# Will this change to a Trainium2 kernel pass its check?

The kernel runs 3 model parts in a row (pythia, gemma, granited) on the 8 cores of one Trainium2 chip. It is written with Tile and Bass and kept as a source tree under src/, which a build step joins into one file. The check builds it, runs it in the instruction-level simulator with the race detector on, and compares the outputs with a reference. The source before the change passes.

## The change

~~~diff
--- a/src/common/stream.py
+++ b/src/common/stream.py
@@ -17,20 +17,20 @@
         self.ring.rotate(-n)
         return lanes
     @contextmanager
-    def section(self, name, before_dma=lambda: None):
+    def section(self, name):
         done = {}
         with self.tc.tile_critical(name=name, done=done) as section:
-            yield Section(self, done, section, before_dma)
+            yield Section(self, done, section)
         self.seen.append(section)
-    def follow(self, owner, loads, holds=None):
-        return LoadList(self, owner, loads, holds)
+    def follow(self, owner, loads):
+        return LoadList(self, owner, loads)
     def load(self, queue, out, in_):
         self.seen.append(queue.dma_start(out=out, in_=in_).ins)
     def hold_section(self, section, inst, why):
         behind(self.tc, section, inst.ins, why)
 class Section:
-    def __init__(self, stream, done, critical, before_dma):
-        self.stream, self.done, self.critical, self.before_dma = stream, done, critical, before_dma
+    def __init__(self, stream, done, critical):
+        self.stream, self.done, self.critical = stream, done, critical
         self.count, self.paced, self.turn = {}, None, 0
     def issue(self, load):
         sp, last = self.stream.nc.sync, {}
@@ -44,7 +44,6 @@
             if load.pace:
                 lane = self.paced[self.turn % load.pace]
                 self.turn += 1
-            self.before_dma()
             if load.pace and lane in self.count:
                 sp.wait_ge(lane, self.count[lane])
             sp.dma_start(out=out, in_=in_).then_inc(lane, 16)
@@ -53,35 +52,30 @@
             self.done.setdefault((lane, count), []).extend(load.tiles)
         return last
 class LoadList:
-    def __init__(self, stream, owner, loads, holds):
-        self.stream, self.owner, self.loads, self.holds = stream, owner, iter(loads), holds or {}
-        self.signals = stream.tc.alloc_semaphore(f"{owner}_signals") if holds else None
-        self.tiles, self.last_dma = {}, {}
-        self.queued = self.issued = self.given = self.newest_used = 0
+    def __init__(self, stream, owner, loads):
+        self.stream, self.owner, self.loads = stream, owner, iter(loads)
+        self.tiles, self.bursts = {}, 0
+        self.signals, self.given = None, 0
+    def issue(self, name, loads, signals=0):
+        with self.stream.section(f"{self.owner}_{name}") as section:
+            if signals:
+                self.stream.nc.sync.wait_ge(self.signals, signals)
+            for load in loads:
+                section.issue(load)
+        self.tiles.update((load.key, load.tiles[0]) for load in loads)
+        return section.critical
     def until(self, key):
         loads = []
         while not loads or loads[-1].key != key:
-            load = next(self.loads)
-            loads.append(load)
-            self.queued += len(load.moves)
-            self.tiles[load.key], self.last_dma[load.key] = load.tiles[0], self.queued - 1
-        name = key if isinstance(key, str) else "_".join(map(str, key))
-        with self.stream.section(f"{self.owner}_{name}", self.hold_next) as section:
-            for load in loads:
-                section.issue(load)
-        return section.critical
-    def __getitem__(self, key):
-        self.newest_used = max(self.newest_used, self.last_dma[key])
-        return self.tiles[key]
-    def hold_next(self):
-        if self.issued in self.holds:
-            self.stream.nc.sync.wait_ge(self.signals, self.holds[self.issued])
-        self.issued += 1
+            loads.append(next(self.loads))
+        return self.issue(key if isinstance(key, str) else "_".join(map(str, key)), loads)
+    def burst(self, n):
+        self.bursts += 1
+        self.issue(f"burst{self.bursts}", [next(self.loads) for _ in range(n)], self.given)
     def signal(self, engine):
-        if not self.holds:
-            return
+        self.signals = self.signals or self.stream.tc.alloc_semaphore(f"{self.owner}_signals")
         engine.nop().then_inc(self.signals, 1)
         self.given += 1
-        for dma, signals in self.holds.items():
-            assert signals != self.given or dma > self.newest_used, (dma, signals)
+    def __getitem__(self, key):
+        return self.tiles[key]
 
--- a/src/gemma/plan.py
+++ b/src/gemma/plan.py
@@ -13,7 +13,7 @@
     "kv_all": area(161.5, 4, "p_out", "g_mid"),
     "x_rows": area(165.5, 2.25, "p_out", "g_mid"),
     "tables": area(167.75, 4, "p_out", "g_mid"),
-    "sums": area(171.75, 2.75, "p_out", "r0d"),
+    "sums": area(171.75, 2.75, "p_out", "r2b"),
     "w_gu0": area(0, 27, "g_attn", "g_mid"),
     "recv_o": area(27, 18, "g_attn", "g_mid"),
     "part_o": area(45, 9, "g_attn", "g_mid"),
@@ -25,24 +25,24 @@
     "act": area(145.5, 2, "g_attn", "g_up"),
     "a_work": area(174.5, 14, "g_attn", "g_mid"),
     "q_work": area(188.5, 8.5, "g_attn", "g_mid"),
-    "small": area(198.5, 8.25, "g_attn", "r0d"),
-    "hid0": area(152.5, 4.5, "g_mid", "r0a"),
-    "hid1": area(157, 4.5, "g_mid", "r0c"),
+    "small": area(198.5, 8.25, "g_attn", "r2b"),
+    "hid0": area(152.5, 4.5, "g_mid", "r0b"),
+    "hid1": area(157, 4.5, "g_mid", "r1d"),
     "w_gu1": area(77.5, 27, "g_up"),
     "w_gu2": area(27, 27, "g_up"),
-    "w_down0": area(0, 13.5, "g_up", "r0c"),
-    "w_down1": area(13.5, 13.5, "g_up", "r0c"),
-    "w_down2": area(104.5, 13.5, "g_up", "r0c"),
-    "recv": area(54, 18, "g_down", "r0d"),
-    "part": area(27, 9, "g_down", "r0d"),
-    "o_mine": area(169.5, 2.25, "g_down", "r0d"),
-    "work": area(144.5, 3, "g_down", "r0d"),
+    "w_down0": area(0, 13.5, "g_up", "r1d"),
+    "w_down1": area(13.5, 13.5, "g_up", "r1d"),
+    "w_down2": area(104.5, 13.5, "g_up", "r1d"),
+    "recv": area(54, 18, "g_down", "r2b"),
+    "part": area(27, 9, "g_down", "r2b"),
+    "o_mine": area(169.5, 2.25, "g_down", "r2b"),
+    "work": area(144.5, 3, "g_down", "r2b"),
     "acc": banks(0, 4, "p_out", "g_down"),
     "turned": banks(4, 2, "p_out", "g_down"),
     "short": banks(6, 2, "p_out", "g_down"),
-    "acc_beside": banks(0, 2, "r0a", "r0d"),
-    "turned_beside": banks(2, 1, "r0a", "r0d"),
-    "short_beside": banks(3, 1, "r0a", "r0d"),
+    "acc_beside": banks(0, 2, "r0a", "r2b"),
+    "turned_beside": banks(2, 1, "r0a", "r2b"),
+    "short_beside": banks(3, 1, "r0a", "r2b"),
 }
 SCRATCH = {
     "q_work": {"junk": 1, "by_cos": 1, "by_sin": 1, "rotated": 4},
--- a/src/gemma/stage_down.py
+++ b/src/gemma/stage_down.py
@@ -50,7 +50,7 @@
     L.exchange.settle()
     L.open_window("end", first.tile)
     L.y = [first] + [Output(L, L.t[f"recv{c}"]) for c in range(NCH - 1)]
-SCRIPT = "D00 D01 D02 X00 D03 D04 D05 X01 D06 D07 X02 D10 D11 D12 X10 D13 S0 D14 N0 F0"
+SCRIPT = "D00 D01 D02 X00 D03 D04 D05 X01 D06 D07 X02 D10 D11 D12 X10 S0 D13 N0 F0"
 def table(L):
     step = lambda do: lambda *numbers: do(L, *numbers)
     return {
--- a/src/granited/layer.py
+++ b/src/granited/layer.py
@@ -2,18 +2,17 @@
 from src.common.names import ALU, F32, P
 from src.common.program import Layer
 from src.granited.config import B
-from src.granited.loads import HOLDS, LAST_OF, all_loads
+from src.granited.loads import all_loads
 from src.granited.plan import WINDOWS
 from src.granited.tables import Tables
 class Granited(Layer):
     def __init__(self, program):
         super().__init__(program, "granited", WINDOWS)
-        self.beside = "_beside"
     def psum(self):
-        return self.ring("products" + self.beside, [P, 512], F32)
+        return self.ring("products", [P, 512], F32)
     def gather(self, name, src, key=None, pattern=GATHER):
-        window = self.first if name in WINDOWS["first"].buffers else self.rest
-        window.gather(self.t[name][:], src, pattern, key)
+        window = next(w for w, spec in WINDOWS.items() if name in spec.buffers)
+        getattr(self, window).gather(self.t[name][:], src, pattern, key)
         return self.t[name]
     def source(self, tag, shape, dtype, align=32):
         self.exchange.settle_key(tag)
@@ -21,14 +20,11 @@
     def weight(self, l, tag, slot):
         n = {"q": 4, "v": 8, "o": 8, "d": 2}[tag]
         return self.w[l, f"{tag}{slot // n}"][:, slot % n]
-    def load(self, stage):
-        self.w.until(LAST_OF[stage])
     def load_early(self):
-        self.w = self.stream.follow("granited", all_loads(self), HOLDS)
-        self.load("g_up")
+        self.w = self.stream.follow("granited", all_loads(self))
+        self.w.until((0, "gu2"))
     def build_early(self):
-        self.load("g_down")
-        self.open_window("first")
+        self.open_window("gathers0")
         self.tables = Tables(self)
 def x_tile(xa, j):
     return xa[:, j // 2, B * (j % 2) : B * (j % 2) + B]
--- a/src/granited/loads.py
+++ b/src/granited/loads.py
@@ -3,9 +3,7 @@
 from src.common.weights import stacked
 from src.granited.config import LAYERS
 from src.granited.plan import PAGES, pages
-PACE = {(0, "k0"): 8, (0, "o0"): 7, (2, "kv"): 6}
-HOLDS = {}
-LAST_OF = {stage: [(l, key) for l, key, _ in pages(stage)][-1] for stage in PAGES}
+PACE = {(0, "k0"): 8, (0, "gu3"): 3}
 def layer_loads(ins, l):
     rows = {
         n: ins[n][l].rearrange("(r q t) n -> q r (t n)", r=8, t=4 if n == "w_down" else 2)
@@ -17,19 +15,20 @@
     k = ins["k_past"][l].rearrange("(i b) o (h s) e -> (b h) i (o s e)", i=2, h=8)
     v = ins["v_past"][l].rearrange("(w c) o (h s) e -> (c h) w (o s e)", c=2, h=64)
     o = stacked(ins["w_o"][l])
-    loads = {"kv": ((2, 8, 128), [(0, rows["w_k"]), (1, rows["w_v"])])}
+    loads = {"kv": ((2, 8, 128), [((0,), rows["w_k"]), ((1,), rows["w_v"])])}
     def cut(name, src, tiles, n, m, width):
         for i in range(tiles):
             part = src[:, n * i : n * (i + 1)]
             slices = [slice(a, a + m) for a in range(0, n, m)]
-            loads[f"{name}{i}"] = (n, width), [(s, part[:, s]) for s in slices]
-    cut("k", k, 2, 1, 1, 2048)
+            loads[f"{name}{i}"] = (n, width), [((s,), part[:, s]) for s in slices]
+    for n in range(2):
+        loads[f"k{n}"] = (1, 2048), [((slice(0, 1), c), k[:, n : n + 1, c]) for c in (slice(0, 1024), slice(1024, 2048))]
     cut("q", rows["w_q"], 2, 4, 2 if l else 4, 512)
     cut("v", v, 2, 8, 4 if l else 8, 256)
     cut("o", o, 2, 8, 4 if l else 8, 256)
     cut("d", rows["w_down"], 4, 2, 1, 1024)
     for n in range(8):
-        loads[f"gu{n}"] = (2, 1, 1024), [(m, rows[w][:, n : n + 1]) for m, w in ((0, "w_gate"), (1, "w_up"))]
+        loads[f"gu{n}"] = (2, 1, 1024), [((m,), rows[w][:, n : n + 1]) for m, w in ((0, "w_gate"), (1, "w_up"))]
     return loads
 def all_loads(L):
     pace, loads = None, [layer_loads(L.ins, l) for l in range(LAYERS)]
@@ -38,5 +37,5 @@
             pace = PACE.get((l, key)) or pace
             shape, moves = loads[l][key]
             t = L.place(f"{key}_{l}", [P, *shape], BF16)
-            yield Load((l, key), t, [(t[:, where], src) for where, src in moves], pace)
+            yield Load((l, key), t, [(t[(slice(None), *where)], src) for where, src in moves], pace)
 
--- a/src/granited/plan.py
+++ b/src/granited/plan.py
@@ -5,31 +5,28 @@
 AREAS = {
     "gathered0": area(76, 5, "g_down", "r1a"),
     "squares0": area(101.75, 0.5, "g_down", "r1a"),
-    "gathered1": area(54, 13, "r1a", "r2d"),
-    "squares1": area(67, 0.75, "r1a", "r2d"),
+    "gathered1": area(147.5, 5, "r1a", "r2a"),
+    "squares1": area(152.5, 0.5, "r1a", "r2a"),
+    "gathered2": area(0, 8, "r2a", "r2d"),
+    "squares2": area(8, 0.25, "r2a", "r2d"),
     "table32": area(103, 0.75, "g_down", "r2d"),
     "consts": area(138, 6.5, "g_down", "r2d"),
-    "kt0": area(85.5, 8.25, "r0a", "r2b"),
-    "kt1": area(147.5, 8.25, "r0c", "r1b"),
+    "kt": area(85.5, 8.25, "r0a", "r2b"),
     "small": area(36, 9, "r0a", "r2d"),
-    "products_beside": banks(4, 4, "r0a", "r0d"),
-    "keys_beside": banks(4, 4, "r0a", "r0d"),
-    "products": banks(0, 4, "r1a", "r2d"),
-    "keys": banks(4, 4, "r1a", "r2d"),
+    "products": banks(4, 4, "r0a", "r2d"),
+    "keys": banks(4, 4, "r0a", "r2d"),
 }
 PAGES = {
     "g_up": {0: "k0 147.5 k1 72 kv 118 q0 122 q1 161.5 v0 165.5 v1 174.5 o0 178.5 o1 182.5 gu0 186.5 gu1 190.5 gu2 194.5"},
     "g_down": {0: "gu3 45 gu4 49 gu5 93.75 gu6 97.75 gu7 126 d0 130 d1 134"},
-    "r0b": {0: "d2 72 d3 118", 1: "k0 122 k1 161.5 kv 81"},
-    "r0c": {1: "q0 165.5 q1 174.5 v0 178.5 v1 182.5"},
-    "r0d": {1: "o0 186.5 o1 190.5 gu0 194.5 gu1 45 gu2 49 gu3 93.75 gu4 97.75 gu5 126"},
-    "r1a": {
-        1: "gu6 130 gu7 134 d0 72 d1 118 d2 0 d3 4",
-        2: "k0 8 k1 12 kv 16 q0 20 q1 104.5 v0 108.5 v1 112.5 o0 27 o1 31 gu0 68 gu1 198.5 gu2 202.5 gu3 157 gu4 122 "
-           "gu5 161.5 gu6 169.5",
-    },
-    "r1b": {2: "gu7 81 d0 165.5 d1 174.5"},
-    "r1c": {2: "d2 178.5 d3 182.5"},
+    "r0b": {0: "d2 147.5 d3 72", 1: "k0 118 k1 122 kv 161.5 q0 81"},
+    "r0c": {1: "q1 165.5 v0 174.5 v1 178.5 o0 182.5"},
+    "r0d": {1: "o1 186.5 gu0 190.5 gu1 194.5 gu2 45 gu3 49 gu4 93.75 gu5 97.75 gu6 126"},
+    "r1a": {1: "gu7 130 d0 134 d1 72 d2 118 d3 122", 2: "k0 153"},
+    "r1b": {2: "k1 161.5 kv 81 q0 165.5"},
+    "r1c": {2: "q1 174.5 v0 178.5 v1 182.5 o0 186.5"},
+    "r1d": {2: "o1 190.5 gu0 194.5 gu1 45 gu2 49 gu3 93.75 gu4 97.75 gu5 126 gu6 130"},
+    "r2a": {2: "gu7 12 d0 16 d1 20 d2 104.5 d3 108.5"},
 }
 LAST_USE = {"k": "a", "kv": "a", "q": "a", "v": "b", "o": "b", "gu": "c", "d": "d"}
 def pages(stage):
@@ -45,10 +42,10 @@
         yield name, (gathered, [P, CORES, 4 * B if name.startswith("hid") else 2 * B])
         if name.startswith("x"):
             yield f"{name}_ss", (squares, [CORES, 2 * B])
-FIRST = dict(buffers("mix0 xm0 hid0 xa1", "gathered0", "squares0"))
-REST = {
-    **dict(buffers("mix1 xm1 hid1 xa2 mix2 xm2 hid2", "gathered1", "squares1")),
-    "last": ("gathered1", [B, CORES, 256]),
-}
-WINDOWS = {"first": Spec(FIRST, len(FIRST), counted=True), "rest": Spec(REST, len(REST))}
+WINDOWS = {}
+for n, names in enumerate(("mix0 xm0 hid0 xa1", "mix1 xm1 hid1 xa2", "mix2 xm2 hid2")):
+    found = dict(buffers(names, f"gathered{n}", f"squares{n}"))
+    if n == 2:
+        found["last"] = ("gathered2", [B, CORES, 256])
+    WINDOWS[f"gathers{n}"] = Spec(found, len(found), counted=True)
 
--- a/src/granited/project.py
+++ b/src/granited/project.py
@@ -3,13 +3,13 @@
 from src.common.pe import accumulate, copy_halves, grouped, product, transposes
 from src.granited.config import B, D, E, EPS, KTW, KV
 from src.granited.layer import pick_rows, x_tile
-def alloc_keys(L, l):
-    L.kt = L.place(f"kt{l % 2}", [128, 16, KTW], BF16)
+def alloc_keys(L):
+    L.kt = L.place("kt", [128, 16, KTW], BF16)
 def prep_keys(L, l, group):
     nc = L.nc
     dst = L.kt[:, :, 0:KV].rearrange("p b (h s) -> p b h s", s=32)
     for half, copy in ((0, nc.scalar.copy), (1, nc.vector.tensor_copy)):
-        ps = L.ring("keys" + L.beside, [128, 4, 16, 8], BF16)
+        ps = L.ring("keys", [128, 4, 16, 8], BF16)
         first = 8 * group + 4 * half
         transposes(nc, [
             (
--- a/src/granited/stage_decoder.py
+++ b/src/granited/stage_decoder.py
@@ -9,18 +9,17 @@
 from src.granited.residual import Residual, first_x, sum_squares
 LN_EXP, TANH = "natural_log_exp_and_others", "exp_and_others"
 ORDERS = (
-    "keys0 keys1 keys2 keys3 rope first kv q score Y0 r0b load soft D15 X11 turn mix tanh D16 D17 X12 D20 input "
-    "D21 out D22 D23 S1 N1 F1 X20 r0c load D24 gate_up D25 D26 ahead D27 X21 D30 D31 next0 D32 D33 X30 S2 N2 F2 "
-    "D34 D35 D36 D37 X31 r0d load Y1 down send next1 next2 next3 S3 N3 F3",
-    "r1a E Y2 Y3 rest load kv q r1b load score soft turn mix tanh out r1c load gate_up ahead next0 r1d down send "
-    "next1 next2 next3",
-    "r2a kv q r2b score soft turn mix tanh out r2c gate_up r2d down",
+    "signal L7 keys0 keys1 keys2 keys3 rope D14 first kv q score Y0 r0b soft D15 X11 turn mix L3 tanh D16 D17 X12 input "
+    "out L3 r0c D20 D21 S1 N1 F1 gate_up L4 r0d D22 D23 X20 D24 down ahead send L8 D25 next0 next1 next2 next3",
+    "r1a open1 kv q score r1b soft D26 turn mix L3 tanh D27 X21 D30 Y1 out L3 r1c D31 D32 gate_up L4 r1d D33 X30 D34 "
+    "S2 N2 F2 down ahead send L8 D35 D36 next0 next1 next2 next3 D37 X31 Y2",
+    "r2a open2 kv q score r2b soft turn mix L5 tanh S3 N3 F3 E out L3 r2c gate_up r2d down Y3",
 )
 def begin(L, y):
     L.arena.enter("r0a")
     L.tables.take_selections()
     L.nc.scalar.preload_act_table_set(LN_EXP)
-    alloc_keys(L, 0)
+    alloc_keys(L)
     L.tables.take_x(y)
     L.residual = Residual(L)
 def load_input(L):
@@ -32,25 +31,22 @@
 def send(L, l):
     L.xa, rows = L.residual.send(f"xa{l + 1}", L.y)
     L.sum_squares = lambda: sum_squares(L, rows)
-def ahead(L, l):
-    alloc_keys(L, l + 1)
+def ahead(L):
+    alloc_keys(L)
     L.nc.scalar.preload_act_table_set(LN_EXP)
-def enter(L, stage):
-    L.arena.enter(stage)
-    if stage == "r1a":
-        L.beside = ""
 def run(L, beside):
     for l in range(LAYERS):
+        stages = {f"r{l}{part}": (lambda stage: lambda: L.arena.enter(stage))(f"r{l}{part}") for part in "abcd"}
         run_script(ORDERS[l], {
-            **{f"r{l}{part}": (lambda stage: lambda: enter(L, stage))(f"r{l}{part}") for part in "abcd"},
-            "load": lambda: L.load(L.arena.stage),
+            **stages, **beside, "L": lambda n: L.w.burst(n), "signal": lambda: L.w.signal(L.nc.vector),
+            "open": lambda n: L.open_window(f"gathers{n}"),
             "keys": lambda n: prep_keys(L, l, n), "next": lambda n: prep_keys(L, l + 1, n),
-            "rope": lambda: L.tables.rope(L.psum()), "first": lambda: first_x(L), "rest": lambda: L.open_window("rest"),
+            "rope": lambda: L.tables.rope(L.psum()), "first": lambda: first_x(L),
             "kv": lambda: project_kv(L, l), "q": lambda: project_q(L, l), "score": lambda: scores(L, l),
             "soft": lambda: softmax(L, l), "turn": lambda: turn(L, l), "mix": lambda: mix(L, l),
             "tanh": lambda: L.nc.scalar.preload_act_table_set(TANH), "input": lambda: load_input(L),
-            "out": lambda: out(L, l), "gate_up": lambda: gate_up(L, l), "ahead": lambda: ahead(L, l),
-            "down": lambda: down(L, l), "send": lambda: send(L, l), **(beside if l < 2 else {}),
+            "out": lambda: out(L, l), "gate_up": lambda: gate_up(L, l), "ahead": lambda: ahead(L),
+            "down": lambda: down(L, l), "send": lambda: send(L, l),
         }, nc=L.nc)
     see_all(L.tc, L.nc.sync, [*L.stream.seen, *L.exchange.seen])
     finish(L, L.residual.last(L.y))
~~~

## Review

The change rewrites load streaming, memory stages and the order of two model parts' work. Which files does src/ hold, so that the semaphores and exchange can be traced?

~~~text
$ wc -l src/*
     1 src/NAME
   206 src/build.py
    90 src/common/arena.py
    10 src/common/attention.py
    76 src/common/columns.py
    28 src/common/consts.py
   106 src/common/exchange.py
    20 src/common/handover.py
    17 src/common/names.py
    41 src/common/norms.py
    25 src/common/order.py
    31 src/common/pe.py
    51 src/common/program.py
    21 src/common/relay.py
    38 src/common/rows.py
    86 src/common/stream.py
    12 src/common/sums.py
    21 src/common/weights.py
    53 src/gemma/attention.py
    28 src/gemma/config.py
    31 src/gemma/layer.py
    68 src/gemma/loads.py
    93 src/gemma/oproj.py
    65 src/gemma/plan.py
    65 src/gemma/qkv.py
    44 src/gemma/stage_attention.py
    62 src/gemma/stage_down.py
    66 src/gemma/stage_up.py
    27 src/gemma/tables.py
    73 src/granited/attend.py
    22 src/granited/config.py
    39 src/granited/layer.py
    41 src/granited/loads.py
    43 src/granited/mlp.py
    53 src/granited/plan.py
    72 src/granited/project.py
    83 src/granited/residual.py
    65 src/granited/stage_decoder.py
    84 src/granited/tables.py
    15 src/main.py
    69 src/pythia/attention.py
    32 src/pythia/config.py
    46 src/pythia/loads.py
    33 src/pythia/mlp.py
    52 src/pythia/norm.py
    43 src/pythia/plan.py
    24 src/pythia/qkv.py
    32 src/pythia/stage_attention.py
    90 src/pythia/stage_norm.py
    49 src/pythia/stage_out.py
    43 src/pythia/tables.py
    49 src/schedule.py
  2634 total
~~~

The listing showed src/common/stream.py and src/common/exchange.py among the shared parts. How does the old stream pace, hold and close its loads?

~~~text
$ cat -n src/common/stream.py | sed -n '1,80p'
1	from collections import deque
2	from contextlib import contextmanager
3	from src.common.order import behind
4	LANES = 16
5	PACED = 8
6	class Load:
7	    def __init__(self, key, tiles, moves, pace=0):
8	        self.key, self.moves, self.pace = key, moves, pace
9	        self.tiles = tiles if isinstance(tiles, list) else [tiles]
10	class Stream:
11	    def __init__(self, tc):
12	        self.tc, self.nc = tc, tc.nc
13	        self.ring = deque(tc.alloc_semaphore(f"lane{n}") for n in range(LANES))
14	        self.seen = []
15	    def take(self, n):
16	        lanes = [self.ring[i] for i in range(n)]
17	        self.ring.rotate(-n)
18	        return lanes
19	    @contextmanager
20	    def section(self, name, before_dma=lambda: None):
21	        done = {}
22	        with self.tc.tile_critical(name=name, done=done) as section:
23	            yield Section(self, done, section, before_dma)
24	        self.seen.append(section)
25	    def follow(self, owner, loads, holds=None):
26	        return LoadList(self, owner, loads, holds)
27	    def load(self, queue, out, in_):
28	        self.seen.append(queue.dma_start(out=out, in_=in_).ins)
29	    def hold_section(self, section, inst, why):
30	        behind(self.tc, section, inst.ins, why)
31	class Section:
32	    def __init__(self, stream, done, critical, before_dma):
33	        self.stream, self.done, self.critical, self.before_dma = stream, done, critical, before_dma
34	        self.count, self.paced, self.turn = {}, None, 0
35	    def issue(self, load):
36	        sp, last = self.stream.nc.sync, {}
37	        if load.pace:
38	            self.paced = self.paced or self.stream.take(PACED)
39	        else:
40	            (lane,) = self.stream.take(1)
41	            if lane in self.count:
42	                sp.wait_ge(lane, self.count[lane])
43	        for out, in_ in load.moves:
44	            if load.pace:
45	                lane = self.paced[self.turn % load.pace]
46	                self.turn += 1
47	            self.before_dma()
48	            if load.pace and lane in self.count:
49	                sp.wait_ge(lane, self.count[lane])
50	            sp.dma_start(out=out, in_=in_).then_inc(lane, 16)
51	            self.count[lane] = last[lane] = self.count.get(lane, 0) + 16
52	        for lane, count in last.items():
53	            self.done.setdefault((lane, count), []).extend(load.tiles)
54	        return last
55	class LoadList:
56	    def __init__(self, stream, owner, loads, holds):
57	        self.stream, self.owner, self.loads, self.holds = stream, owner, iter(loads), holds or {}
58	        self.signals = stream.tc.alloc_semaphore(f"{owner}_signals") if holds else None
59	        self.tiles, self.last_dma = {}, {}
60	        self.queued = self.issued = self.given = self.newest_used = 0
61	    def until(self, key):
62	        loads = []
63	        while not loads or loads[-1].key != key:
64	            load = next(self.loads)
65	            loads.append(load)
66	            self.queued += len(load.moves)
67	            self.tiles[load.key], self.last_dma[load.key] = load.tiles[0], self.queued - 1
68	        name = key if isinstance(key, str) else "_".join(map(str, key))
69	        with self.stream.section(f"{self.owner}_{name}", self.hold_next) as section:
70	            for load in loads:
71	                section.issue(load)
72	        return section.critical
73	    def __getitem__(self, key):
74	        self.newest_used = max(self.newest_used, self.last_dma[key])
75	        return self.tiles[key]
76	    def hold_next(self):
77	        if self.issued in self.holds:
78	            self.stream.nc.sync.wait_ge(self.signals, self.holds[self.issued])
79	        self.issued += 1
80	    def signal(self, engine):
~~~

What do the gemma steps D, X, S, N, F, Y and E do in src/gemma/stage_down.py?

~~~text
$ cat -n src/gemma/stage_down.py | sed -n '1,62p'
1	from src.common.handover import Output
2	from src.common.names import ALU, BF16, CORES, F32, P
3	from src.common.norms import square_sum
4	from src.common.order import no_dep, run_script
5	from src.common.pe import accumulate, copy_in_turn
6	from src.gemma.config import DS, JG, MJ, NCH, TC
7	from src.gemma.oproj import power, row_mean, row_sum
8	from src.gemma.plan import PIECES
9	def project_down(L, c, b):
10	    nc = L.nc
11	    if b == 0:
12	        L.exchange.settle_key(("part", c - 2))
13	        L.part[c] = L.place("part", [P, CORES, DS], BF16, bufs=2)
14	    ps = L.acc([P, DS])
15	    accumulate(nc, ps[:], [
16	        (L.hid[c // 2][:, k, c % 2, :], L.w_down[k // JG][:, k % JG, b * DS : (b + 1) * DS]) for k in range(MJ)
17	    ])
18	    copy_in_turn(nc, b)(L.part[c][:, b, :], ps[:])
19	def exchange_piece(L, c, n):
20	    L.layout.scatter(L.end, L.t[f"recv{c}"], L.part[c], slice(*PIECES[c][n]), ("part", c))
21	def sum_rows(L, c):
22	    nc = L.nc
23	    L.ps_y2[c] = L.short([P, DS])
24	    L.layout.add_parts(L.ps_y2[c], L.t[f"recv{c}"])
25	    L.st_mine[2, c] = L.shelf("work").tile("ss2", [P, 1], F32, bufs=2)
26	    if c == 0:
27	        L.squares = L.shelf("work").tile("squares", [P, DS], BF16)
28	    inst = square_sum(nc, L.squares[:], L.ps_y2[c][:], L.st_mine[2, c][:])
29	    if c:
30	        no_dep(L.tc, inst.ins, L.last_square.ins, "nothing reads the squares")
31	    L.last_square = inst
32	    L.y2[c] = L.shelf("work").tile("y2", [P, DS], F32, bufs=2)
33	    nc.vector.tensor_tensor(L.y2[c][:], L.ps_y2[c][:], L.gains[:, 2, :], ALU.mult)
34	def row_norm(L, c):
35	    total = row_sum(L, L.st_mine[2, c])
36	    r3 = L.shelf("work").tile("r3", [P, 1], F32, bufs=2)
37	    row_mean(L, r3, total)
38	    power(L, r3)
39	    L.nc.vector.scalar_tensor_tensor(
40	        L.o_mine[:, c, :], L.y2[c][:], r3[:], L.x1[:, c, :], ALU.mult, ALU.add
41	    )
42	def finish(L, c):
43	    to = L.layout.send_to_root if c else L.layout.gather
44	    to(L.end, L.y[c].tile, L.o_mine[:, c, :])
45	def store(L, c):
46	    L.y[c].store(slice(c * TC, (c + 1) * TC), L.y[c].tile[:].rearrange("t b f -> t (b f)"))
47	def begin(L):
48	    L.o_mine = L.place("o_mine", [P, NCH, DS], BF16)
49	    first = Output.place(L, "y1", [P, CORES, DS])
50	    L.exchange.settle()
51	    L.open_window("end", first.tile)
52	    L.y = [first] + [Output(L, L.t[f"recv{c}"]) for c in range(NCH - 1)]
53	SCRIPT = "D00 D01 D02 X00 D03 D04 D05 X01 D06 D07 X02 D10 D11 D12 X10 D13 S0 D14 N0 F0"
54	def table(L):
55	    step = lambda do: lambda *numbers: do(L, *numbers)
56	    return {
57	        "D": step(project_down), "X": step(exchange_piece), "S": step(sum_rows), "N": step(row_norm),
58	        "F": step(finish), "Y": step(store), "E": L.exchange.settle,
59	    }
60	def run(L):
61	    run_script(SCRIPT, table(L), nc=L.nc)
62	    L.beside = "_beside"
~~~

Where does each granited script step lead in the old stage decoder?

~~~text
$ cat -n src/granited/stage_decoder.py | sed -n '1,65p'
1	from src.common.handover import Output
2	from src.common.names import BF16
3	from src.common.order import run_script, see_all
4	from src.common.pe import copy_in_turn, transposes
5	from src.granited.attend import mix, scores, softmax, turn
6	from src.granited.config import B, LAYERS
7	from src.granited.mlp import down, gate_up, out_proj
8	from src.granited.project import alloc_keys, prep_keys, project_kv, project_q
9	from src.granited.residual import Residual, first_x, sum_squares
10	LN_EXP, TANH = "natural_log_exp_and_others", "exp_and_others"
11	ORDERS = (
12	    "keys0 keys1 keys2 keys3 rope first kv q score Y0 r0b load soft D15 X11 turn mix tanh D16 D17 X12 D20 input "
13	    "D21 out D22 D23 S1 N1 F1 X20 r0c load D24 gate_up D25 D26 ahead D27 X21 D30 D31 next0 D32 D33 X30 S2 N2 F2 "
14	    "D34 D35 D36 D37 X31 r0d load Y1 down send next1 next2 next3 S3 N3 F3",
15	    "r1a E Y2 Y3 rest load kv q r1b load score soft turn mix tanh out r1c load gate_up ahead next0 r1d down send "
16	    "next1 next2 next3",
17	    "r2a kv q r2b score soft turn mix tanh out r2c gate_up r2d down",
18	)
19	def begin(L, y):
20	    L.arena.enter("r0a")
21	    L.tables.take_selections()
22	    L.nc.scalar.preload_act_table_set(LN_EXP)
23	    alloc_keys(L, 0)
24	    L.tables.take_x(y)
25	    L.residual = Residual(L)
26	def load_input(L):
27	    L.tables.halve_gains()
28	    L.residual.load(L.tables.x_own)
29	def out(L, l):
30	    L.xm, rows = L.residual.send(f"xm{l}", out_proj(L, l))
31	    L.sum_squares = lambda: sum_squares(L, rows)
32	def send(L, l):
33	    L.xa, rows = L.residual.send(f"xa{l + 1}", L.y)
34	    L.sum_squares = lambda: sum_squares(L, rows)
35	def ahead(L, l):
36	    alloc_keys(L, l + 1)
37	    L.nc.scalar.preload_act_table_set(LN_EXP)
38	def enter(L, stage):
39	    L.arena.enter(stage)
40	    if stage == "r1a":
41	        L.beside = ""
42	def run(L, beside):
43	    for l in range(LAYERS):
44	        run_script(ORDERS[l], {
45	            **{f"r{l}{part}": (lambda stage: lambda: enter(L, stage))(f"r{l}{part}") for part in "abcd"},
46	            "load": lambda: L.load(L.arena.stage),
47	            "keys": lambda n: prep_keys(L, l, n), "next": lambda n: prep_keys(L, l + 1, n),
48	            "rope": lambda: L.tables.rope(L.psum()), "first": lambda: first_x(L), "rest": lambda: L.open_window("rest"),
49	            "kv": lambda: project_kv(L, l), "q": lambda: project_q(L, l), "score": lambda: scores(L, l),
50	            "soft": lambda: softmax(L, l), "turn": lambda: turn(L, l), "mix": lambda: mix(L, l),
51	            "tanh": lambda: L.nc.scalar.preload_act_table_set(TANH), "input": lambda: load_input(L),
52	            "out": lambda: out(L, l), "gate_up": lambda: gate_up(L, l), "ahead": lambda: ahead(L, l),
53	            "down": lambda: down(L, l), "send": lambda: send(L, l), **(beside if l < 2 else {}),
54	        }, nc=L.nc)
55	    see_all(L.tc, L.nc.sync, [*L.stream.seen, *L.exchange.seen])
56	    finish(L, L.residual.last(L.y))
57	def finish(L, res):
58	    nc = L.nc
59	    o = L.small("osb", [B, 128, 2], BF16)
60	    for t in range(2):
61	        ps = L.ring("products", [B, 128], BF16)
62	        transposes(nc, [(ps[:], res[:, 32 * t : 32 * t + 32])], L.ident[:])
63	        copy_in_turn(nc, t + 1)(o[:, :, t], ps[:])
64	    y = Output(L, L.gather("last", o[:].rearrange("b q t -> b (q t)"), "o"))
65	    y.store(slice(None), y.tile[:].rearrange("b r n -> b (r n)"), by_all=True, queue=nc.scalar)
~~~

The windows that replace first and rest need the exchange. How is a window opened, counted, keyed, and settled in src/common/exchange.py?

~~~text
$ cat -n src/common/exchange.py | sed -n '1,80p'
1	from typing import NamedTuple
2	import concourse.bass as bass
3	from concourse.libnrt import PhysicalAddress, get_dma_mask_from_physical, logical_to_physical_core_id
4	from src.common.names import CORES, ENG, GROUP
5	from src.common.order import no_dep
6	GATHER = "R p f -> S p R f"
7	SCATTER = "R p S f -> S p R f"
8	RING = 56
9	IN_FLIGHT = 6
10	DMA_ENGINES = 16
11	class Spec(NamedTuple):
12	    buffers: dict
13	    arrivals: int
14	    counted: bool = False
15	    @property
16	    def slots(self):
17	        return self.arrivals + (IN_FLIGHT if self.counted else 0)
18	class Exchange:
19	    def __init__(self, tc):
20	        self.tc, self.nc = tc, tc.nc
21	        self.sent = []
22	        self.seen = []
23	        self.windows = 0
24	    def open(self, name, buffers, slots, counted=False):
25	        self.windows += 1
26	        return Window(self, name, buffers, slots, counted)
27	    def settle(self, left=0):
28	        while len(self.sent) > left:
29	            self.wait_sent(0)
30	    def settle_key(self, key):
31	        for i in reversed(range(len(self.sent))):
32	            if self.sent[i][4] == key:
33	                self.wait_sent(i)
34	    def wait_sent(self, i):
35	        window, slot, n, source, _ = self.sent.pop(i)
36	        window.cc.wait_inc(slot, n, acquire_for_writing=[source], block_collective=True)
37	        window.free_sent.append(slot)
38	class Window:
39	    def __init__(self, exchange, name, buffers, slots, counted):
40	        self.exchange, self.counted = exchange, counted
41	        every = [b[:] for b in buffers]
42	        sems = RING if exchange.windows == 1 else slots
43	        with exchange.tc.collective(replica_groups=GROUP, sems=sems, shared_outs=every, stream=name) as cc:
44	            cc.wait_entry_barrier(synchronizes=every)
45	        self.cc, self.free, self.free_sent = cc, list(cc.sems)[-slots:], []
46	    def slot(self):
47	        return self.free.pop(0)
48	    def sent_slot(self):
49	        if not self.counted:
50	            return None
51	        self.exchange.settle(IN_FLIGHT - 1)
52	        return self.free_sent.pop() if self.free_sent else self.slot()
53	    def gather(self, out, in_, pattern, key=None, **sizes):
54	        self._broadcast("repeat", out, in_, pattern, key, sizes)
55	    def scatter(self, out, in_, pattern, key=None, **sizes):
56	        self._broadcast("rearrange", out, in_, pattern, key, sizes)
57	    def _broadcast(self, form, out, in_, pattern, key, sizes):
58	        sent, recv = self.sent_slot(), self.slot()
59	        inc = self.cc.remote_dma_broadcast_einops(
60	            out, in_, remote_sem=recv, local_sem=sent, sizes=sizes or None, **{form: pattern}
61	        )
62	        self.exchange.seen.append(self.cc.wait_inc(recv, inc, acquire=[out]).ins)
63	        if self.counted:
64	            n = self.exchange.nc.gpsimd.remote_dma_broadcast_local_sem_inc
65	            self.exchange.sent.append((self, sent, n, in_, key))
66	        else:
67	            self.exchange.seen.append(self.cc.last_trigger.ins)
68	    def send(self, moves_of, engines, out, source, arrivals, key=None):
69	        sent, recv = self.sent_slot(), self.slot()
70	        ends = set()
71	        for arm in self.exchange.tc.SwitchCoreId([ENG.Pool], n=128):
72	            rank = arm.logical % CORES
73	            moves = moves_of(rank)
74	            self.cc.remote_dma_fused(transfers_to(arm, moves, recv.sem, engines), local_sem=sent)
75	            ends.add(len(moves) * engines)
76	            if arrivals(rank):
77	                self.cc.wait_inc(recv, arrivals(rank), acquire=[out])
78	        (end,) = ends
79	        self.exchange.sent.append((self, sent, end, source, key))
80	    def to_pair(self, halves, mine):
~~~

The scripts give loads of 7, 3, 3, 4, 8, then 3, 3, 4, 8, then 5, 3. Hazards: counted sends left unsettled at the end, SP waits on signals, missing E before open1. src/common/exchange.py lines 63 to 65 show that counted windows record sends. Which places in src/ settle sends, follow loads or signal?

~~~text
$ grep -rnE 'settle|follow\(|\.signal|\.until\(|holds|before_dma|last_dma|\.beside|open_window|see_all|\.load\(' src
src/pythia/stage_out.py:22:            L.stream.load(nc.sync, xs[:, tiles, at : at + c], x[:, tiles, cols])
src/pythia/stage_out.py:24:                L.stream.load(nc.sync, bs[:, n, at : at + c], ins[name][cols].partition_broadcast(P))
src/pythia/stage_out.py:31:    L.open_window("out_window", L.y.tile)
src/pythia/stage_attention.py:29:    L.stream.follow("pythia", late_loads(L)).until("late")
src/pythia/loads.py:20:    return L.w_qkv[n].load(by_partition(L.ins[("w_q", "w_k", "w_v")[n]]), half)
src/pythia/loads.py:39:        L.w_up.load(by_partition(L.ins["w_up"])),
src/pythia/loads.py:44:    down = L.w_down.load(by_partition(L.ins["w_down"]))
src/schedule.py:41:    gemma_up.load(gemma)
src/gemma/layer.py:10:        self.rotary, self.beside = [], ""
src/gemma/layer.py:20:        return self.ring("acc" + self.beside, shape, F32)
src/gemma/layer.py:22:        return self.ring("turned" + self.beside, shape, dtype)
src/gemma/layer.py:24:        return self.ring("short" + self.beside, shape, F32)
src/gemma/layer.py:26:        self.loads = self.stream.follow("gemma", all_loads(self))
src/gemma/layer.py:27:        self.loads.until("gains")
src/gemma/layer.py:29:        self.open_window("pair")
src/gemma/stage_attention.py:42:    L.loads.until("gate_up0")
src/gemma/stage_attention.py:43:    L.open_window("rows")
src/gemma/loads.py:57:    yield L.w_k.load(by_partition(L.ins["w_k"]))
src/gemma/loads.py:58:    yield L.w_v.load(by_partition(L.ins["w_v"]))
src/gemma/loads.py:61:        yield L.w_q.load(by_partition(L.ins["w_q"]), half)
src/gemma/loads.py:63:    yield L.w_o.load(stacked(L.ins["w_o"]))
src/gemma/stage_down.py:12:        L.exchange.settle_key(("part", c - 2))
src/gemma/stage_down.py:50:    L.exchange.settle()
src/gemma/stage_down.py:51:    L.open_window("end", first.tile)
src/gemma/stage_down.py:58:        "F": step(finish), "Y": step(store), "E": L.exchange.settle,
src/gemma/stage_down.py:62:    L.beside = "_beside"
src/gemma/stage_up.py:60:    section = L.loads.until("gate_up1")
src/gemma/stage_up.py:62:    L.loads.until("gate_up2")
src/gemma/stage_up.py:63:    L.loads.until("w_down")
src/gemma/oproj.py:14:        L.exchange.settle_key(("part_o", c - 2))
src/gemma/oproj.py:82:    L.exchange.settle_key(("x1t", c - 3))
src/common/handover.py:20:        self.program.stream.load(self.nc.gpsimd, out, rows[:, at])
src/common/stream.py:20:    def section(self, name, before_dma=lambda: None):
src/common/stream.py:23:            yield Section(self, done, section, before_dma)
src/common/stream.py:25:    def follow(self, owner, loads, holds=None):
src/common/stream.py:26:        return LoadList(self, owner, loads, holds)
src/common/stream.py:32:    def __init__(self, stream, done, critical, before_dma):
src/common/stream.py:33:        self.stream, self.done, self.critical, self.before_dma = stream, done, critical, before_dma
src/common/stream.py:47:            self.before_dma()
src/common/stream.py:56:    def __init__(self, stream, owner, loads, holds):
(78 lines in all)
~~~

What does src/granited/residual.py send, and from which sources?

~~~text
$ cat -n src/granited/residual.py | sed -n '1,80p'
1	from src.common.arena import DMA_ALIGN
2	from src.common.names import ACTF, ALU, BF16, F32
3	from src.common.pe import accumulate, product
4	from src.granited.config import B, LAYERS
5	ONE_ROW = "R p f -> S (R p) f"
6	class Residual:
7	    ORDER = [(which, l) for l in range(LAYERS) for which in (1, 0)]
8	    def __init__(self, L):
9	        self.L = L
10	        self.sent = 0
11	    def _gain(self, table, n):
12	        which, l = self.ORDER[n]
13	        return table[:, which, l if which else l + 1, :]
14	    def _next_gx(self):
15	        L = self.L
16	        self.gx = L.small("gx", [128, 64], F32, bufs=2)
17	        L.nc.vector.tensor_tensor(
18	            self.gx[:].rearrange("q (t b) -> q t b", t=2),
19	            self.x[:].rearrange("q (t b) -> q t b", t=2),
20	            self._gain(L.tables.gains, self.sent).unsqueeze(2).to_broadcast([128, 2, B]),
21	            op=ALU.mult,
22	        )
23	    def load(self, xs):
24	        L = self.L
25	        ps = L.psum()
26	        for t in range(2):
27	            product(L.nc, ps[:, 32 * t : 32 * t + 32], xs[:, t::2], L.ident[0:B, 0:B])
28	        self.x = L.small("resid", [128, 64], F32, bufs=2)
29	        L.nc.vector.tensor_copy(self.x[:], ps[:, 0:64])
30	        self._next_gx()
31	    def send(self, name, y):
32	        L, nc = self.L, self.L.nc
33	        pay = L.source("pay", [128, 64], BF16, DMA_ALIGN)
34	        half = self._gain(L.tables.half_gains, self.sent)
35	        for t in range(2):
36	            s = slice(32 * t, 32 * t + 32)
37	            nc.vector.scalar_tensor_tensor(
38	                pay[:, s], y[:, s], half[:, t : t + 1], self.gx[:, s], op0=ALU.mult, op1=ALU.add
39	            )
40	        L.w.signal(nc.vector)
41	        got = L.gather(name, pay[:], "pay")
42	        x = L.small("resid", [128, 64], F32, bufs=2)
43	        nc.vector.scalar_tensor_tensor(x[:], y, 0.5, self.x[:], op0=ALU.mult, op1=ALU.add)
44	        self.x = x
45	        self.sent += 1
46	        sq = L.small("sq", [128, 64], BF16)
47	        nc.vector.tensor_tensor(sq[:], x[:], x[:], op=ALU.mult)
48	        ps = L.psum()
49	        accumulate(nc, ps[0:1, 0:B], [(L.consts.ones[:, 0:1], sq[:, B * t : B * t + B]) for t in range(2)])
50	        row = L.source("row", [1, 2 * B], BF16)
51	        nc.vector.tensor_copy(row[:, 0:B], ps[0:1, 0:B])
52	        nc.vector.tensor_tensor(row[:, B : 2 * B], ps[0:1, 0:B], row[:, 0:B], op=ALU.subtract)
53	        got_ss = L.gather(name + "_ss", row[:], "row", ONE_ROW)
54	        if self.sent < len(self.ORDER) - 1:
55	            self._next_gx()
56	        return got, got_ss
57	    def last(self, y):
58	        out = self.L.small("lastx", [128, 64], BF16)
59	        self.L.nc.vector.scalar_tensor_tensor(out[:], y, 0.5, self.x[:], op0=ALU.mult, op1=ALU.add)
60	        return out
61	def sum_squares(L, rows):
62	    ss = L.psum()[:, 0:B]
63	    accumulate(L.nc, ss, [(L.consts.ones[0:8, :], rows[:, B * h : B * h + B]) for h in range(2)])
64	    return ss
65	def first_x(L):
66	    nc, c = L.nc, L.tables
67	    xa = L.small("xa_0", [128, 8, 64], BF16)
68	    sq = L.small("sq_0", [128, 512], BF16)
69	    ps = L.psum()
70	    for j in range(16):
71	        product(nc, ps[:, B * j : B * j + B], c.x_all[:, j::16], L.ident[0:B, 0:B])
72	    nc.vector.tensor_tensor(
73	        xa[:].rearrange("p r (t b) -> p (r t) b", b=B),
74	        ps[:].rearrange("p (j b) -> p j b", b=B),
75	        c.gain0[:].unsqueeze(2).to_broadcast([128, 16, B]),
76	        op=ALU.mult,
77	    )
78	    nc.scalar.activation(sq[:], ps[:], ACTF.Square)
79	    L.xa, L.sum_squares = xa, lambda: first_sum_squares(L, sq)
80	def first_sum_squares(L, sq):
~~~

Where does mix in src/granited/attend.py signal and send?

~~~text
$ cat -n src/granited/attend.py | sed -n '1,73p'
1	from src.common.arena import DMA_ALIGN
2	from src.common.attention import exponentials, inverse_sums, negated_max
3	from src.common.names import ALU, BF16, F32
4	from src.common.pe import copy_halves, grouped, product
5	from src.granited.config import B, G, KTW, KV
6	def scores(L, l):
7	    L.sc = L.psum()
8	    block = lambda i, j: (L.tables.qpad[:, j, 32 * i : 32 * i + 32], L.kt[:, 4 * j + i, 0 : KV + 1])
9	    for _ in grouped(L.nc, L.sc[:, 0 : KV + 1], 4, block):
10	        pass
11	def softmax(L, l):
12	    nc, c, sc = L.nc, L.tables, L.sc
13	    st = L.small("st2", [128, 8], F32)
14	    negated_max(nc, st[:, 1:2], sc[:, 0 : KV + 1])
15	    p = L.p = L.small("p", [128, KTW], BF16)
16	    exponentials(nc, p[:, 0 : KV + 1], sc[:, 0 : KV + 1], st[:, 1:2], st[:, 2:3])
17	    nc.scalar.copy(c.vnew[0:32, :], L.vn[0:32, 0:128])
18	    inverse_sums(nc, st[:, 3:4], st[:, 2:3])
19	    diag = L.diag = L.small("diag", [128, 128], BF16)
20	    nc.vector.tensor_scalar(diag[:], L.ident[:], st[:, 3:4], None, op0=ALU.mult)
21	    hotp = L.hotp = L.small("hotp", [128, 32], BF16)
22	    nc.vector.scalar_tensor_tensor(
23	        hotp[:], c.hot, st[:, 3:4], p[:, KV : KV + 1].to_broadcast([128, 32]), op0=ALU.mult, op1=ALU.mult
24	    )
25	def turn(L, l):
26	    nc, c, ptb = L.nc, L.tables, L.tables.ptb
27	    pt = L.psum()
28	    p4 = L.p[:, 0:KV].rearrange("p (h s) -> p h s", s=4)
29	    d4 = L.diag[:].rearrange("p (v h x) -> p v h x", h=2, x=8)
30	    for s in range(4):
31	        for h in range(2):
32	            product(nc, pt[64 * h : 64 * h + 64, 64 * s : 64 * s + 64], p4[:, :, s], d4[:, :, h, :])
33	    pn = L.psum()
34	    product(nc, pn[0:32, 0:128], L.hotp[:], L.ident[:])
35	    copy_halves(
36	        L.tc, nc,
37	        lambda s, h: (
38	            ptb[s].rearrange("p s (v x) -> p s v x", x=16)[:, :, :, 8 * h : 8 * h + 8],
39	            pt[s, 0:256].rearrange("p (s v x) -> p s v x", s=4, x=8),
40	        ),
41	    )
42	    nc.scalar.copy(c.pnew[0:32, :], pn[0:32, 0:128])
43	def mix(L, l):
44	    nc, c = L.nc, L.tables
45	    mx = L.psum()
46	    out = mx[:, 0:256].rearrange("p (s v c h g) -> p s v c h g", s=2, c=2, h=2, g=G)
47	    rhs = c.ptb[:].rearrange("p s (v c h g) -> p s v c h g", c=2, h=2, g=G)
48	    for w in range(16):
49	        h, v = divmod(w, 8)
50	        for i in range(2):
51	            first, last = w + i == 0, w + i == 16
52	            if last:
53	                nc.tensor.matmul(mx[0:64, 0:128], c.vnew[:, 0:64], c.pnew[:], start=False, stop=False)
54	            nc.tensor.matmul(
55	                out[:, :, v, :, h], L.weight(l, "v", w)[:, 128 * i : 128 * i + 128],
56	                rhs[:, 2 * i : 2 * i + 2, v, :, h], start=first, stop=last,
57	            )
58	    gather_mix(L, l, mx)
59	def gather_mix(L, l, mx):
60	    nc = L.nc
61	    mt = L.source("mt", [128, 2, B], BF16, DMA_ALIGN)
62	    part = L.small("part", [64, 128], F32)
63	    nc.scalar.copy(part[:], mx[64:128, 128:256])
64	    a, b = (
65	        x.rearrange("p (n h t d) -> p d t h n", h=2, t=2, d=2) for x in (mx[0:64, 0:128], part[:])
66	    )
67	    for d in range(2):
68	        nc.vector.tensor_tensor(
69	            mt[64 * d : 64 * d + 64].rearrange("p t (h n) -> p t h n", h=2),
70	            a[:, d], b[:, d], op=ALU.add,
71	        )
72	    L.w.signal(nc.vector)
73	    L.mix = L.gather(f"mix{l}", mt[:].rearrange("p t b -> p (t b)"), "mt")
~~~

What do the MLP steps gate_up, down and out_proj read, signal and send in src/granited/mlp.py?

~~~text
$ cat -n src/granited/mlp.py | sed -n '1,43p'
1	from src.common.arena import DMA_ALIGN
2	from src.common.names import ACTF, ALU, BF16, F32
3	from src.common.norms import half_inverse_root_dve
4	from src.common.pe import accumulate, grouped
5	from src.granited.config import B, D, EPS
6	from src.granited.layer import pick_rows, x_tile
7	def out_proj(L, l):
8	    y, mix = L.psum(), L.mix
9	    for t in range(2):
10	        accumulate(L.nc, y[:, 32 * t : 32 * t + 32], [
11	            (L.weight(l, "o", j)[:, t::2], mix[:, j // 2, 32 * (j % 2) : 32 * (j % 2) + 32]) for j in range(16)
12	        ])
13	    return y[:, 0:64]
14	def gate_up(L, l):
15	    nc = L.nc
16	    gu = L.psum()
17	    st = L.small("stm", [128, 8], F32)
18	    columns = lambda i, j: L.w[l, f"gu{i // 2}"][:, :, 0, 512 * (i % 2) + 128 * j : 512 * (i % 2) + 128 * j + 128]
19	    for i in grouped(nc, gu[:, 0:256], 16, lambda i, j: (x_tile(L.xm, i), columns(i, j))):
20	        if i == 4:
21	            pick_rows(L, L.sum_squares(), 1.0 / D, st[:, 0:1])
22	            rh, rr = half_inverse_root_dve(nc, st, EPS)
23	    th = L.small("th", [128, 128], F32)
24	    nc.scalar.activation(th[:], gu[:, 0:128], ACTF.Tanh, scale=rh)
25	    ga = L.small("ga", [128, 128], F32)
26	    nc.vector.scalar_tensor_tensor(ga[:], th[:], 1.0, gu[:, 0:128], op0=ALU.add, op1=ALU.mult)
27	    hid = L.small("hid", [128, 128], BF16)
28	    nc.vector.scalar_tensor_tensor(hid[:], ga[:], rr, gu[:, 128:256], op0=ALU.mult, op1=ALU.mult)
29	    ht = L.source("ht", [128, 128], BF16, DMA_ALIGN)
30	    nc.vector.transpose(ht[:], hid[:].rearrange("p (f t) -> p t f", t=4))
31	    L.w.signal(nc.vector)
32	    L.hid = L.gather(f"hid{l}", ht[:], "ht")
33	def down(L, l):
34	    hid, y = L.hid, L.psum()
35	    for t in range(2):
36	        accumulate(L.nc, y[:, B * t : B * t + B], [
37	            (
38	                L.weight(l, "d", j // 4)[:, 256 * (j % 4) + t : 256 * (j % 4) + 256 : 2],
39	                hid[:, j // 4, B * (j % 4) : B * (j % 4) + B],
40	            )
41	            for j in range(32)
42	        ])
43	    L.y = y[:, 0:64]
~~~

LoadList.signal in mix, send and gate_up becomes active. How does src/main.py set scheduling?

~~~text
$ cat -n src/main.py | sed -n '1,15p'
1	from src.common.program import Program
2	from src.gemma.config import input_shard_spec as spec_gemma
3	from src.gemma.plan import AREAS as areas_gemma
4	from src.granited.config import input_shard_spec as spec_granited
5	from src.granited.plan import AREAS as areas_granited
6	from src.pythia.config import input_shard_spec as spec_pythia
7	from src.pythia.plan import AREAS as areas_pythia
8	from src.schedule import SHARED, STAGES, run
9	SPECS = {"pythia": spec_pythia, "gemma": spec_gemma, "granited": spec_granited}
10	PLANS = {"pythia": areas_pythia, "gemma": areas_gemma, "granited": areas_granited, "shared": SHARED}
11	def input_shard_spec():
12	    return {f"{layer}_{name}": axes for layer, spec in SPECS.items() for name, axes in spec().items()}
13	def tile_stack_pythia_gemma_granited_kernel(tc, ins, outs):
14	    with Program(tc, ins, outs, STAGES, PLANS) as program, tc.manual_schedule():
15	        run(program)
~~~

src/main.py line 14 traces under manual_schedule. The settlement at the end is open. Which lines in lib/concourse/tile.py speak of sends with a local semaphore that are not waited for, and of REBASE?

~~~text
$ grep -rnE 'local_sem|REBASE|rebase|in flight|never waited|unwaited|not waited' lib/concourse/tile.py
(library or docs, not printed)
~~~

The grep pointed to lib/concourse/tile.py lines 632 to 665 on local semaphores and REBASE. What must be waited for before a REBASE, and how may sems slots be reused?

~~~text
$ cat -n lib/concourse/tile.py | sed -n '600,668p'
(library or docs, not printed)
~~~

Each signal nop is traced ahead of the burst that waits for it. After E, the local sends of xm2, xm2_ss, hid2 and last stay unwaited. The hazard left is the local increments of gathers2 after E.

## Verdict

1. The change moves loads into bursts behind vector signals, keeps one kt, moves granited to banks 4 to 7 and counts the sends of three gather windows.
2. Loads: bursts 7+3+3+4+8, 3+3+4+8 and 5+3, after 12 early ones, make 63 = 3 x 21.
3. Signals: stream.py increments on nc.vector before each burst is traced, and main.py line 14 uses manual_schedule, so the SP wait likely cannot block.
4. Chunk order: S1 N1 F1 precede X21, and S2 N2 F2 precede X31. X21 and X31 write recv2 and recv3, F1 and F2 write recv0 and recv1.
5. Main risk: before, window rest was uncounted and exchange.py line 67 gave its last trigger to see_all. Now gathers2 is counted, and E settles ahead of out. The sends of xm2, xm2_ss, hid2 and last follow E, and no settling of them was seen. tile.py lines 641 to 662 ask for an executed last wait on a slot that local_sem= names. Their local increments are likely unordered with the final clear. Whether the build or the simulator reports this stays open; semaphore race is the likeliest.

Forecast: semaphore race.

## The check

~~~text
tile_stack_pythia_gemma_granited.py: 50 modules, 2461 lines
E   concourse.bass_interp.WorkerRaceCondition: Worker process crashed during simulation: 2 (exit code 1), 4 (exit code 1), 5 (exit code 1), 6 (exit code 1), 7 (exit code 1), 8 (exit code 1)
E   Worker 2 raised bass_rust.SemaphoreRace: Pool (I-15838) clears semaphore 140:collective_20_88 from 64 to 0 but is not ordered after these increments of it, which may then land after it:
E     Pool (I-9266) (incremented it to 64)
E   (The other workers' errors are in this exception's `raised`, and on stderr.)
1 failed
~~~

## Finding the cause

The check confirmed a semaphore race: Pool clears semaphore 140, collective_20_88, at I-15838 without order after an increment by I-9266 to 64. Which source lines does check.log give for I-9266, I-15838 and the other workers' errors?

~~~text
$ grep -rnE 'I-9266|SemaphoreRace|collective_[0-9]+_|I-15838|incremented it' check.log
30:bass_rust.SemaphoreRace: Pool (I-15838) clears semaphore 140:collective_20_88 from 64 to 0 but is not ordered after these increments of it, which may then land after it:
45:bass_rust.SemaphoreRace: Pool (I-15838) clears semaphore 140:collective_20_88 from 64 to 0 but is not ordered after these increments of it, which may then land after it:
60:bass_rust.SemaphoreRace: Pool (I-15838) clears semaphore 140:collective_20_88 from 64 to 0 but is not ordered after these increments of it, which may then land after it:
75:bass_rust.SemaphoreRace: Pool (I-15838) clears semaphore 140:collective_20_88 from 64 to 0 but is not ordered after these increments of it, which may then land after it:
90:bass_rust.SemaphoreRace: Pool (I-15838) clears semaphore 140:collective_20_88 from 64 to 0 but is not ordered after these increments of it, which may then land after it:
105:bass_rust.SemaphoreRace: Pool (I-15838) clears semaphore 140:collective_20_88 from 64 to 0 but is not ordered after these increments of it, which may then land after it:
121:E   Worker 2 raised bass_rust.SemaphoreRace: Pool (I-15838) clears semaphore 140:collective_20_88 from 64 to 0 but is not ordered after these increments of it, which may then land after it:
122:E     Pool (I-9266) (incremented it to 64)
~~~

Which lines in src/ settle sends or use sent slots, and does any follow E in layer 2?

~~~text
$ grep -rnE 'settle|wait_sent|sent_slot|counted' src
src/gemma/plan.py:59:    }, arrivals=2 * NCH, counted=True),
src/gemma/plan.py:63:    }, arrivals=3 * NCH, counted=True),
src/gemma/plan.py:64:    "end": Spec({f"recv{c}": ("recv", [P, CORES, DS]) for c in range(NCH)}, sum(map(len, PIECES)) + NCH, counted=True),
src/gemma/stage_down.py:12:        L.exchange.settle_key(("part", c - 2))
src/gemma/stage_down.py:50:    L.exchange.settle()
src/gemma/stage_down.py:58:        "F": step(finish), "Y": step(store), "E": L.exchange.settle,
src/gemma/oproj.py:14:        L.exchange.settle_key(("part_o", c - 2))
src/gemma/oproj.py:82:    L.exchange.settle_key(("x1t", c - 3))
src/common/exchange.py:14:    counted: bool = False
src/common/exchange.py:17:        return self.arrivals + (IN_FLIGHT if self.counted else 0)
src/common/exchange.py:24:    def open(self, name, buffers, slots, counted=False):
src/common/exchange.py:26:        return Window(self, name, buffers, slots, counted)
src/common/exchange.py:27:    def settle(self, left=0):
src/common/exchange.py:29:            self.wait_sent(0)
src/common/exchange.py:30:    def settle_key(self, key):
src/common/exchange.py:33:                self.wait_sent(i)
src/common/exchange.py:34:    def wait_sent(self, i):
src/common/exchange.py:39:    def __init__(self, exchange, name, buffers, slots, counted):
src/common/exchange.py:40:        self.exchange, self.counted = exchange, counted
src/common/exchange.py:48:    def sent_slot(self):
src/common/exchange.py:49:        if not self.counted:
src/common/exchange.py:51:        self.exchange.settle(IN_FLIGHT - 1)
src/common/exchange.py:58:        sent, recv = self.sent_slot(), self.slot()
src/common/exchange.py:63:        if self.counted:
src/common/exchange.py:69:        sent, recv = self.sent_slot(), self.slot()
src/common/program.py:51:        setattr(self, name, self.exchange.open(f"{self.owner}_{name}", tiles, spec.slots, spec.counted))
src/granited/layer.py:18:        self.exchange.settle_key(tag)
src/granited/plan.py:50:    WINDOWS[f"gathers{n}"] = Spec(found, len(found), counted=True)
~~~

In what order do the steps open2, E, out, gate_up, down and the finish come in the changed src/granited/stage_decoder.py?

~~~text
$ grep -rnE 'E |open|finish|see_all|"last"' src/granited/stage_decoder.py
3:from src.common.order import run_script, see_all
14:    "r1a open1 kv q score r1b soft D26 turn mix L3 tanh D27 X21 D30 Y1 out L3 r1c D31 D32 gate_up L4 r1d D33 X30 D34 "
16:    "r2a open2 kv q score r2b soft turn mix L5 tanh S3 N3 F3 E out L3 r2c gate_up r2d down Y3",
42:            "open": lambda n: L.open_window(f"gathers{n}"),
51:    see_all(L.tc, L.nc.sync, [*L.stream.seen, *L.exchange.seen])
52:    finish(L, L.residual.last(L.y))
53:def finish(L, res):
60:    y = Output(L, L.gather("last", o[:].rearrange("b q t -> b (q t)"), "o"))
~~~

The grep over src/ shows E in layer 2 as the last word that settles everything; later settle_key and settle(5) leave sends open. The grep of check.log printed no source lines for I-9266 or I-15838. Does leaving gathers2 uncounted, as window rest was, cure the race?

SemaphoreRace: Pool I-15838 clears semaphore 140, collective_20_88, from 64 to 0 with no order behind the increment by Pool I-9266. Line 50 of src/granited/plan.py makes all three gather windows counted. A counted send names a local slot, and src/common/exchange.py line 36 holds its wait. In line 16 of src/granited/stage_decoder.py, E settles the open sends before out; xm2, xm2_ss, hid2 and last are sent after it. Line 51 of exchange.py waits before a send only when six sends are already open, so four stay unwaited when the kernel ends and clears the slots. I-9266 is likely one of these sends. Before the change these buffers lay in window rest, uncounted, so Tile tracked their completion.

~~~diff
--- a/src/granited/plan.py
+++ b/src/granited/plan.py
@@ -47,5 +47,5 @@
     found = dict(buffers(names, f"gathered{n}", f"squares{n}"))
     if n == 2:
         found["last"] = ("gathered2", [B, CORES, 256])
-    WINDOWS[f"gathers{n}"] = Spec(found, len(found), counted=True)
+    WINDOWS[f"gathers{n}"] = Spec(found, len(found), counted=n < 2)
 
~~~

The race on collective_20_88 should be gone: E then waits for each counted send, and the five sends of gathers2 complete on semaphores that Tile tracks. The check likely passes; an error hidden behind this race remains possible.

~~~text
tile_stack_pythia_gemma_granited.py: 50 modules, 2461 lines
Relative error of output 0 in the simulator: 3.907e-03
Relative error of output 1 in the simulator: 6.517e-03
Relative error of output 2 in the simulator: 7.697e-03
1 passed
~~~

## Why

Line 50 of src/granited/plan.py in the change made gathers2 a counted window. In layer 2 the word E settles the open sends before out, so xm2, xm2_ss, hid2 and last are sent after it. Line 51 of src/common/exchange.py waits only while more than five sends are open, so these four local counts had no wait. The run stopped with SemaphoreRace: Pool I-15838 clears collective_20_88 without order after an increment by Pool I-9266. With counted=n < 2 as the sole edit, the check passed. The runs do not show which send I-9266 is, or whether each of the four would race.

Counted sends left open after the last E failed here at a semaphore clear, while the source before the change and the version that passed had only uncounted sends after their last E.

Read before the verdict: src/common/stream.py:1-80, src/gemma/stage_down.py:1-62, src/granited/stage_decoder.py:1-65, src/common/exchange.py:1-80, src/granited/residual.py:1-80, src/granited/attend.py:1-73, src/granited/mlp.py:1-43, src/main.py:1-15, lib/concourse/tile.py:600-668.
